# Will this change to a Trainium2 kernel pass its check?

The kernel runs 3 model parts in a row (f5, fnetb, gmlpl) on the 8 cores of one Trainium2 chip. It is written with Tile and Bass and kept as a source tree under src/, which a build step joins into one file. The check builds it, runs it in the instruction-level simulator with the race detector on, and compares the outputs with a reference. The source before the change passes.

## The change

~~~diff
--- a/src/f5/config.py
+++ b/src/f5/config.py
@@ -28,9 +28,9 @@
     ("condr", 256, "start", "f5_front"), ("cond_t", 512, "start", "f5_front"), ("cond_s", 512, "start", "f5_front"),
     ("cond_c", 32, "start", "f5_qkv"), ("bmod", 2048, "start", "f5_qkv"), ("mod_mine", 2048, "start", "f5_front"),
     ("mod_mine_b", 4096, "f5_mod", "f5_qkv"), ("vT0", 768, "f5_qkv", "f5_att"), ("vT1", 768, "f5_qkv", "f5_att"), ("mod_rows", 2048, "start", "f5_qkv"), ("mod_rest", 4096, "start", "f5_ffn"),
-    ("mod_c", 64, "f5_mod", "f5_qkv"), ("mod1", 32, "f5_mod", "f5_qkv"), ("mod0", 32, "f5_mod", "f5_qkv"),
+    ("mod_c", 32, "f5_mod", "f5_qkv"), ("mod1", 32, "f5_mod", "f5_qkv"), ("mod0", 32, "f5_mod", "f5_qkv"),
     ("x_st0", 96, "start", "f5_qkv"), ("x_st1", 96, "start", "f5_qkv"), ("x_mv0", 32, "start", "f5_qkv"), ("x_mv1", 32, "start", "f5_qkv"),
-    ("xhat0", 2048, "x0", "f5_mod"), ("xhat1", 2048, "x0", "f5_mod"), ("xT0", 6144, "x0", "f5_att"), ("xT1", 6144, "x0", "f5_att"),
+    ("xhat0", 2048, "x0", "f5_qkv"), ("xhat1", 2048, "x0", "f5_qkv"), ("xT0", 6144, "x0", "f5_att"), ("xT1", 6144, "x0", "f5_att"),
     ("bqkv", 768, "start", "f5_qkv"), ("c_q", 32, "f5_mod", "f5_qkv"), ("c_k", 32, "f5_mod", "f5_qkv"), ("c_v", 32, "f5_mod", "f5_att"),
     ("cs", 768, "start", "f5_qkv"), ("csT", 1536, "f5_mod", "f5_qkv"), ("rope", 768, "f5_mod", "f5_qkv"),
     ("rope_f", 1536, "start", "f5_qkv"), ("cosT", 1536, "f5_mod", "f5_qkv"), ("sinT", 1536, "f5_mod", "f5_qkv"),
@@ -51,7 +51,7 @@
     PLAN += norms.plan(f"ln_{_n}", _g.G, "f5_out", _b) + ffn.plan(_n, _w, 2 * _w, "f5_out", _b)
 for _g in range(3):
     PLAN += [(f"mix{_g}", 512, "f5_att", "f5_out"), (f"got{_g}", 512, "start", "f5_out" if _g else "f5_ffn")]
-PLAN += [(f"x{_i}", 2048, "start" if _i < 2 else "x0", "f5_mod") for _i in range(6)]
+PLAN += [(f"x{_i}", 2048, "x0" if _i else "start", "f5_qkv") for _i in range(6)]
 PLAN += [(f"wmod{_m}", 2048, "start" if _m < 2 else "x0", "f5_mod" if _m < 2 else "f5_qkv") for _m in range(6)]
 PLAN += [(f"w{_n}", 2048, "x0", "f5_qkv") for _n in "kqv"] + [(f"w{_n}_m{_i}", 1024, "f5_qkv", "f5_att") for _n in "kqv" for _i in range(2)]
 for _w in WEIGHTS:
--- a/src/f5/front.py
+++ b/src/f5/front.py
@@ -5,33 +5,27 @@
 def load(env, *tiles):
     for i in tiles:
         x = env.w.setdefault("x_tiles", {})[i] = env.sb(f"x{i}", [128, C.D])
-        env.stream.load(x, [(x[:], env.ins["f5_x"][128 * i:128 * i + 128, :])], env.nc.scalar if i == 1 else None, SHORT if i >= 3 else None)
-def statistics(env, i, st):
-    nc, x = env.nc, env.w["x_tiles"][i]
-    for u in range(2):
-        nc.vector.bn_stats(st[:, u, :], x[:, 512 * u:512 * u + 512])
-    mv = env.fp(f"x_mv{i % 2}", [128, 2])
-    nc.vector.bn_aggr(mv[:], st[:].rearrange("p a b -> p (a b)"))
-    norms.rstd(env, mv[:, 1:2])
-    return mv
-def turn(env, i, mv, xT):
-    nc = env.nc
-    xhat = env.sb(f"xhat{i % 2}", [128, C.D])
-    nc.vector.tensor_scalar(xhat[:], env.w["x_tiles"][i][:], mv[:, 0:1], mv[:, 1:2], ALU.subtract, ALU.mult)
-    ps = env.ps("x_t", 2 + i % 2, (128, 8, 128), BF)
-    for k in range(8):
-        nc.tensor.transpose(ps[:, k, :], xhat[:, k:C.D:8], env.consts.ident[:])
-    at = 128 * (i % 3)
-    nc.scalar.copy(xT[i // 3][:, :, at:at + 128], ps[:])
-def run(env, xT):
-    st = [env.fp(f"x_st{i}", [128, 3, 6]) for i in range(2)]
-    for tile in st:
-        norms.floor(env.nc, tile[:, 2, :], C.EPS * C.D)
-    mv = statistics(env, 0, st[0])
-    yield
-    for i in range(6):
-        ahead = statistics(env, i + 1, st[(i + 1) % 2]) if i < 5 else None
-        turn(env, i, mv, xT)
-        mv = ahead
-        yield
+        env.stream.load(x, [(x[:], env.ins["f5_x"][128 * i:128 * i + 128, :])], run=SHORT if i >= 3 else None)
+class Front:
+    def __init__(self, env, xT):
+        self.env, self.xT, self.mv = env, xT, {}
+        self.st = [env.fp(f"x_st{i}", [128, 3, 6]) for i in range(2)]
+        for tile in self.st:
+            norms.floor(env.nc, tile[:, 2, :], C.EPS * C.D)
+    def measure(self, i):
+        nc, x, st = self.env.nc, self.env.w["x_tiles"][i], self.st[i % 2]
+        for u in range(2):
+            nc.vector.bn_stats(st[:, u, :], x[:, 512 * u:512 * u + 512])
+        mv = self.mv[i] = self.env.fp(f"x_mv{i % 2}", [128, 2])
+        nc.vector.bn_aggr(mv[:], st[:].rearrange("p a b -> p (a b)"))
+        norms.rstd(self.env, mv[:, 1:2])
+    def turn(self, i):
+        env, nc, mv = self.env, self.env.nc, self.mv[i]
+        xhat = env.sb(f"xhat{i % 2}", [128, C.D])
+        nc.vector.tensor_scalar(xhat[:], env.w["x_tiles"][i][:], mv[:, 0:1], mv[:, 1:2], ALU.subtract, ALU.mult)
+        ps = env.ps("x_t", 2 + i % 2, (128, 8, 128), BF)
+        for k in range(8):
+            nc.tensor.transpose(ps[:, k, :], xhat[:, k:C.D:8], env.consts.ident[:])
+        at = 128 * (i % 3)
+        nc.scalar.copy(self.xT[i // 3][:, :, at:at + 128], ps[:])
 
--- a/src/f5/layer.py
+++ b/src/f5/layer.py
@@ -9,9 +9,11 @@
 from src.f5 import block, config as C, front, modulation, qkv, rope
 BIASES = {"bo": "f5_b_o", "bup": "f5_b_up", "bdown": "f5_b_down"}
 HEAD = [
-    ("start", "x", lambda env: front.load(env, 0)), ("start", "cond", modulation.load), ("start", "x", lambda env: front.load(env, 1)),
-    ("x0", "bmod", modulation.load_bias), ("x0", "m", lambda env: modulation.load_weights(env, 0, 1)), ("x0", "x", lambda env: front.load(env, 2, 3, 4)),
-    ("x0", "rope", rope.load), ("x0", "x", lambda env: front.load(env, 5)), *(("x0", n, lambda env, n=n: qkv.load(env, n)) for n in "kqv"),
+    ("start", "x", lambda env: front.load(env, 0)), ("start", "cond", modulation.load), ("start", "bmod", modulation.load_bias),
+    ("x0", "m", lambda env: modulation.load_weights(env, 1)), ("x0", "x", lambda env: front.load(env, 1)),
+    ("x0", "m", lambda env: modulation.load_weights(env, 0)), ("x0", "x", lambda env: front.load(env, 2, 3)),
+    ("x1", "x", lambda env: front.load(env, 4)), ("x1", "k", lambda env: qkv.load(env, "k")), ("x1", "rope", rope.load),
+    ("x1", "q", lambda env: qkv.load(env, "q")), ("x1", "x", lambda env: front.load(env, 5)), ("x1", "v", lambda env: qkv.load(env, "v")),
     ("x1", "bqkv", qkv.load_bias), ("x1", "m", lambda env: modulation.load_weights(env, 2, 5, 3, 4)), *C.WO.entries("f5_w_o"),
 ]
 def loads(rows, tables):
@@ -22,62 +24,64 @@
 def head(env, ex, heads):
     w = env.w
     q, k, v = heads
+    warm(env, 6, 6)
     qkv.fill(env, heads)
     modulation.clear(env, ex)
     xT = [env.sb(f"xT{u}", [128, 8, 384]) for u in range(2)]
-    stage, tables = front.run(env, xT), rope.tables(env, *w["rope"])
-    sc = modulation.silu_column(env, w["cond"], lambda: next(stage))
-    qkv.rows_of_ones(env, k)
+    norm = front.Front(env, xT)
+    sc = modulation.silu_column(env, w["cond"], lambda: norm.measure(0))
     product = modulation.Product(env, "mod_ps", 1, modulation.FIRST, turned=True)
     product.bias(w["bmod"])
-    rest = modulation.Rest(env, w["bmod"])
-    mine = modulation.first(env, product, sc, w["wmod"])
+    product.one(1)
+    warm(env, 2, 6)
+    mine, mm = modulation.first(env, product, sc, w["wmod"])
     rows = modulation.send(ex, mine)
+    env.stream.hold(mm)
     for name in ("x1", "f5_mod"):
         env.enter(name)
-    env.consts.pick(env)
-    warm(env, 2, 6)
-    next(stage)
+    tables, rest = rope.tables(env, *w["rope"]), modulation.Rest(env, w["bmod"])
+    norm.measure(1)
+    norm.turn(0)
+    warm(env, 4, 6)
+    norm.measure(2)
+    norm.turn(1)
+    warm(env, 4, 6)
+    norm.measure(3)
+    norm.turn(2)
     warm(env, 3, 6)
-    next(stage)
-    warm(env, 2, 6)
-    next(stage)
-    next(tables)
-    warm(env, 2, 6)
-    next(stage)
-    warm(env, 3, 6)
-    next(stage)
-    warm(env, 2, 6)
-    next(stage)
-    warm(env, 2, 6)
+    norm.measure(4)
     gain = modulation.gain_and_shift(env, rows)
     next(gain)
-    tables, (g1, m0) = run_to_end(tables), run_to_end(gain)
-    warm(env, 3, 6)
+    norm.turn(3)
+    next(tables)
+    g1, m0 = run_to_end(gain)
     wk = qkv.scale(env, "k", g1)
-    projection = qkv.Projection(env, xT, *tables)
+    norm.measure(5)
+    projection = qkv.Projection(env, xT, None, None)
     k0 = projection.begin(wk, 0, 384)
-    ck = qkv.column(env, "k", w["bqkv"], m0, 1)
+    projection.tables, projection.rope = run_to_end(tables)
+    norm.turn(4)
+    ck, cq, cv = (qkv.column(env, name, w["bqkv"], m0, 1) for name in "kqv")
+    wq = qkv.scale(env, "q", g1)
+    norm.turn(5)
+    q0 = projection.begin(wq, 0, 256)
+    projection.end(k0, ck, k)
+    values = qkv.Values(env, xT, v, qkv.scale(env, "v", g1), cv)
+    q1 = projection.begin(wq, 256, 512)
+    projection.end(q0, cq, q)
     for name in ("f5_front", "f5_qkv"):
         env.enter(name)
     k1 = projection.begin(wk, 384, 768)
-    projection.end(k0, ck, k)
-    wq = qkv.scale(env, "q", g1)
-    cq = qkv.column(env, "q", w["bqkv"], m0, 1)
-    q1 = projection.begin(wq, 256, 512)
+    projection.end(q1, cq, q)
+    values.first(2)
     projection.end(k1, ck, k)
     rest.weights(sc, w["wmod"])
     rest.take(env)
-    wv = qkv.scale(env, "v", g1)
-    values = qkv.Values(env, xT, v, wv, qkv.column(env, "v", w["bqkv"], m0, 1))
-    values.first(2)
     q2 = projection.begin(wq, 512, 768)
-    projection.end(q1, cq, q)
     rest = rest.send(env, ex)
-    q0 = projection.begin(wq, 0, 256)
-    projection.end(q2, cq, q)
     attention = Attention(env, *heads, values)
-    projection.end(q0, cq, q, attention.start)
+    projection.end(q2, cq, q, attention.start)
+    env.consts.pick(env)
     return attention, rest
 def run(env, ex):
     w = env.w
--- a/src/f5/modulation.py
+++ b/src/f5/modulation.py
@@ -1,6 +1,6 @@
 from concourse import mybir
 from src.common.env import ACT, ALU, BF
-FIRST, REST = (0, 1), ((2, 5), (3, 4))
+FIRST, REST = (1, 0), ((2, 5), (3, 4))
 def load(env):
     cond = env.sb("condr", [1, 128])
     env.stream.load(cond, [(cond[:], env.ins["f5_cond"][:, :])], env.nc.scalar)
@@ -37,7 +37,8 @@
         for j in range(4):
             out = self.ps[32 * j:32 * j + 32, :]
             out = out.rearrange("q (p k) -> q p k", k=4) if self.turned else out
-            self.nc.tensor.matmul(out, left(self.which[j // 2]), cut(right(j // 2), j % 2, self.turned), start=start, stop=not start)
+            mm = self.nc.tensor.matmul(out, left(self.which[j // 2]), cut(right(j // 2), j % 2, self.turned), start=start, stop=not start)
+        return mm
     def bias(self, b):
         self.add(lambda m: self.eighth[:, m:m + 1].to_broadcast([6, 32]), lambda i: b[:], True)
     def one(self, m):
@@ -45,12 +46,11 @@
             if self.which[j // 2] == m:
                 self.nc.tensor.matmul(self.ps[32 * j:32 * j + 32, :], self.eighth[0:1, 0:1].to_broadcast([1, 32]), self.ones[0:1, :], start=False, stop=False)
     def weights(self, sc, w):
-        self.add(lambda m: sc[:].to_broadcast([128, 32]), lambda i: w[self.which[i]][:], False)
+        return self.add(lambda m: sc[:].to_broadcast([128, 32]), lambda i: w[self.which[i]][:], False)
 def first(env, product, sc, w):
-    product.weights(sc, w)
-    mine = env.fp("mod_mine", [128, 512])
+    mine, mm = env.fp("mod_mine", [128, 512]), product.weights(sc, w)
     env.nc.scalar.copy(mine[:], product.ps[:])
-    return mine
+    return mine, mm
 def send(ex, mine):
     return ex.gather("mod_rows", mine[0:128:32, :], "R j c -> S (R j) c")
 def clear(env, ex):
@@ -77,17 +77,16 @@
 def pair(tile, i):
     both = tile[:, i, :].bitcast(BF)
     return both[:, 0:512], both[:, 512:1024]
-def vector(out, m):
-    return out[:].rearrange("p k (m h) -> p m h k", m=2)[:, m]
 def gain_and_shift(env, rows):
-    nc, both, ps = env.nc, env.fp("mod_c", [128, 4, 4]), env.ps("mod_c_ps", 1, (128, 4, 32))
+    nc, ps = env.nc, env.ps("mod_c_ps", 1, (128, 4, 32))
     for k in range(4):
         nc.tensor.transpose(ps[:, k, :], rows[:, k:512:4], env.consts.ident_f[0:32, 0:32])
     yield
-    nc.vector.tensor_reduce(both[:], ps[:].rearrange("p k (r j) -> p k j r", j=4), mybir.AxisListType.X, ALU.add)
-    g1, m0 = env.fp("mod1", [128, 8]), env.sb("mod0", [128, 8])
-    nc.vector.tensor_scalar(g1[:].rearrange("p (h k) -> p h k", h=2), vector(both, 1), 1.0, None, ALU.add)
-    nc.vector.tensor_copy(m0[:].rearrange("p (h k) -> p h k", h=2), vector(both, 0))
+    g1, shift, m0 = env.fp("mod1", [128, 8]), env.fp("mod_c", [128, 8]), env.sb("mod0", [128, 8])
+    turned = ps[:].rearrange("p k (r m h) -> p m h k r", m=2, h=2)
+    for i, vector in enumerate((g1, shift)):
+        nc.vector.tensor_reduce(vector[:].rearrange("p (h k) -> p h k", h=2), turned[:, i], mybir.AxisListType.X, ALU.add)
+    nc.scalar.copy(m0[:], shift[:])
     return g1, m0
 def spread_matmuls(env, ps, rest, group, which):
     n, w = group.rows, group.W
--- a/src/f5/qkv.py
+++ b/src/f5/qkv.py
@@ -27,10 +27,8 @@
     env.nc.vector.memset(v[:, :, :, 64:65], 1.0)
     for tile in (*k, *(t for head in q for t in head)):
         env.nc.vector.memset(tile[64:128, :], 0.0)
-def rows_of_ones(env, k):
     for tile in k:
-        for lo in (0, 384):
-            env.nc.scalar.copy(tile[64:65, lo:lo + 384], env.consts.ones[64:65, 0:384])
+        env.nc.gpsimd.memset(tile[64:65, :], 1.0)
 class Values:
     def __init__(self, env, xT, v, w, col):
         self.env, self.xT, self.v, self.w, self.col = env, xT, v, w, col
@@ -57,8 +55,8 @@
             mm = self.env.nc.tensor.transpose(ps[:, i, :], self.turned[i // 3][:, 128 * (i % 3):128 * (i % 3) + 128], self.env.consts.ident[:])
         return s.mark("pe", mm), lambda: self.env.nc.scalar.copy(self.v[:, :, :, 0:64], ps.rearrange("p i (h e) -> p i h e", h=2))
 class Projection:
-    def __init__(self, env, xT, cosT, sinT, rope):
-        self.env, self.nc, self.xT, self.tables, self.rope, self.n = env, env.nc, xT, (cosT, sinT), rope, 0
+    def __init__(self, env, xT, tables, rope):
+        self.env, self.nc, self.xT, self.tables, self.rope, self.n = env, env.nc, xT, tables, rope, 0
     def begin(self, w, lo, hi):
         i, self.n = self.n % 2, self.n + 1
         nc, ps, at = self.nc, self.env.ps(f"qk_ps{i}", 5 + i), lo
--- a/src/f5/rope.py
+++ b/src/f5/rope.py
@@ -29,8 +29,8 @@
     out = [env.sb(name, [128, C.T]) for name in ("cosT", "sinT")]
     for i in range(2):
         for u in range(2):
-            ps = env.ps(f"cs_{i}{u}", (5, 6, 7, 5)[2 * i + u])
+            ps = env.ps(f"cs_{i}{u}", (6, 7, 1, 3)[2 * i + u])
             nc.tensor.matmul(ps[:, 0:384], rope[0:64, 128 + 128 * i:256 + 128 * i], csT[:, 384 * u:384 * u + 384], start=True, stop=True)
             nc.scalar.copy(out[i][:, 384 * u:384 * u + 384], ps[:, 0:384])
-    return out[0], out[1], rope
+    return out, rope
 
--- a/src/schedule.py
+++ b/src/schedule.py
@@ -67,11 +67,11 @@
     next(gm)
     next(cold)
     folded.join("gate", w["gm_gate"][0])
+    folded.gate_bias(*w["gm_gate"], 7)
     next(hot)
     next(hot, None)
     f5.store_early(env, ex, ex.landed["h_all"])
     next(gm)
-    folded.gate_bias(*w["gm_gate"], 7)
     next(cold)
     next(gm)
     fnetb.store_set(env, ex, 1, ex.landed["side_got"])
~~~

## Review

The diff moves lifetimes in src/f5/config.py, reorders head in src/f5/layer.py and moves PSUM banks in src/f5/rope.py. Which sizes and phases does the unchanged config give its tiles?

~~~text
$ cat -n src/f5/config.py | sed -n '1,75p'
1	from src.common import ffn, norms
2	from src.common.cores import EIGHT
3	from src.common.env import BF, F32
4	from src.common.stream import Blocks
5	T, D, HID, HEADS, DH = 768, 1024, 2048, 2, 64
6	EPS = 1e-6
7	SHARDS = {
8	    "f5_cond": (None, EIGHT), "f5_w_mod": (EIGHT, None),
9	    "f5_w_q": (None, EIGHT), "f5_w_k": (None, EIGHT), "f5_w_v": (None, EIGHT),
10	    "f5_b_q": (EIGHT,), "f5_b_k": (EIGHT,), "f5_b_v": (EIGHT,),
11	}
12	class Group:
13	    def __init__(self, name, first, n_sets):
14	        self.name, self.first, self.n_sets = name, first, n_sets
15	        self.slots = 2 * n_sets
16	        self.rows = 32 * n_sets
17	        self.G = 128 // self.rows
18	        self.W = D // self.G
19	LATE, EARLY = Group("late", 1, 2), Group("early", 0, 1)
20	WO = Blocks("wo", 8, D, 4, "f5_mod", "f5_ffn")
21	WUP = Blocks("wup", 8, HID, 1, "f5_mod", "f5_early")
22	WDOWN = Blocks("wdown", 16, D, 4, "f5_front", "f5_early")
23	WEIGHTS = [WO, WUP, WDOWN]
24	BUFFERS = {"mod_rows": ([32, 512], F32), "mod_rest": ([128, 2, 512], F32), **{f"got{g}": ([128, 2, 128], BF) for g in range(3)},
25	           **{f"y{g}_all": ([128, 2, 768], BF) for g in (2, 1)}}
26	REST_BUFFERS = {"y_early_all": ([128, 2, 1024], BF), "y_late_end": ([128, 4, 256], BF)}
27	PLAN = [
28	    ("condr", 256, "start", "f5_front"), ("cond_t", 512, "start", "f5_front"), ("cond_s", 512, "start", "f5_front"),
29	    ("cond_c", 32, "start", "f5_qkv"), ("bmod", 2048, "start", "f5_qkv"), ("mod_mine", 2048, "start", "f5_front"),
30	    ("mod_mine_b", 4096, "f5_mod", "f5_qkv"), ("vT0", 768, "f5_qkv", "f5_att"), ("vT1", 768, "f5_qkv", "f5_att"), ("mod_rows", 2048, "start", "f5_qkv"), ("mod_rest", 4096, "start", "f5_ffn"),
31	    ("mod_c", 64, "f5_mod", "f5_qkv"), ("mod1", 32, "f5_mod", "f5_qkv"), ("mod0", 32, "f5_mod", "f5_qkv"),
32	    ("x_st0", 96, "start", "f5_qkv"), ("x_st1", 96, "start", "f5_qkv"), ("x_mv0", 32, "start", "f5_qkv"), ("x_mv1", 32, "start", "f5_qkv"),
33	    ("xhat0", 2048, "x0", "f5_mod"), ("xhat1", 2048, "x0", "f5_mod"), ("xT0", 6144, "x0", "f5_att"), ("xT1", 6144, "x0", "f5_att"),
34	    ("bqkv", 768, "start", "f5_qkv"), ("c_q", 32, "f5_mod", "f5_qkv"), ("c_k", 32, "f5_mod", "f5_qkv"), ("c_v", 32, "f5_mod", "f5_att"),
35	    ("cs", 768, "start", "f5_qkv"), ("csT", 1536, "f5_mod", "f5_qkv"), ("rope", 768, "f5_mod", "f5_qkv"),
36	    ("rope_f", 1536, "start", "f5_qkv"), ("cosT", 1536, "f5_mod", "f5_qkv"), ("sinT", 1536, "f5_mod", "f5_qkv"),
37	    ("rope_c0", 768, "f5_qkv", "f5_qkv"), ("rope_c1", 768, "f5_qkv", "f5_qkv"),
38	    ("rope_s0", 768, "f5_qkv", "f5_qkv"), ("rope_s1", 768, "f5_qkv", "f5_qkv"),
39	    *((f"q_a{_h}{_g}", 512, "x1", "f5_att") for _h in range(2) for _g in range(3)),
40	    ("k_a0", 1536, "x1", "f5_att"), ("k_a1", 1536, "x1", "f5_att"),
41	    ("v_a", 1568, "x1", "f5_att"), ("neg_m", 32, "f5_att", "f5_att"),
42	    ("p0", 9216, "f5_att", "f5_att"), ("p1", 9216, "f5_att", "f5_att"), ("rec", 64, "f5_att", "f5_att"), ("sent", 32, "f5_att", "f5_att"),
43	    ("y1_all", 3072, "start", "gm_in"), ("y2_all", 3072, "start", "gm_in"), ("y_late_end", 2048, "fn1_mix", "gm_in"), ("y_early_all", 4096, "fn1_mix", "gm_in"),
44	]
45	for _g, _b in ((LATE, "f5_ffn"), (EARLY, "f5_early")):
46	    _n, _w = _g.name, _g.W
47	    PLAN += [(f"gate_a_{_n}", 4 * _w, "f5_att", _b), (f"gate_f_{_n}", 4 * _w, "f5_att", _b), (f"scale_{_n}", 4 * _w, "f5_att", _b), (f"shift_{_n}", 4 * _w, "f5_att", _b), (f"x_{_n}", 2 * _w, "f5_qkv" if _g is LATE else "f5_sent", _b),
48	             (f"mixT_{_n}", 16 * _g.rows, "f5_out", "f5_out" if _g is LATE else "f5_ffn"), (f"tmp_{_n}", 4 * _w, "f5_out", _b),
49	             (f"x1_{_n}", 4 * _w, "f5_out", _b), (f"h_{_n}", 2 * _w, "f5_out", _b),
50	             (f"y_{_n}", 2 * _w if _g is LATE else 2 * D, "f5_ffn", "gm_in")]
51	    PLAN += norms.plan(f"ln_{_n}", _g.G, "f5_out", _b) + ffn.plan(_n, _w, 2 * _w, "f5_out", _b)
52	for _g in range(3):
53	    PLAN += [(f"mix{_g}", 512, "f5_att", "f5_out"), (f"got{_g}", 512, "start", "f5_out" if _g else "f5_ffn")]
54	PLAN += [(f"x{_i}", 2048, "start" if _i < 2 else "x0", "f5_mod") for _i in range(6)]
55	PLAN += [(f"wmod{_m}", 2048, "start" if _m < 2 else "x0", "f5_mod" if _m < 2 else "f5_qkv") for _m in range(6)]
56	PLAN += [(f"w{_n}", 2048, "x0", "f5_qkv") for _n in "kqv"] + [(f"w{_n}_m{_i}", 1024, "f5_qkv", "f5_att") for _n in "kqv" for _i in range(2)]
57	for _w in WEIGHTS:
58	    PLAN += _w.plan()
~~~

The diff moves the call of gate_bias in src/schedule.py. Which order of phases and layers does that file set?

~~~text
$ cat -n src/schedule.py | sed -n '1,80p'
1	from src.common import consts
2	from src.common.arena import Arena
3	from src.common.env import Env
4	from src.common.exchange import round_of
5	from src.common.order import run as run_to_end
6	from src.common.stream import Stream
7	from src.common.warm import warm
8	from src.f5 import config as f5_config, layer as f5
9	from src.fnetb import config as fnetb_config, layer as fnetb, mixing, tables as fnetb_tables
10	from src.gmlpl import config as gmlpl_config, layer as gmlpl, tables as gmlpl_tables
11	STAGES = ["start", "x0", "x1", "f5_mod", "f5_front", "f5_qkv", "f5_att", "f5_sent", "f5_out", "f5_norm", "f5_ffn",
12	          "fn0_mix", "fn0_ffn", "fn0_rest", "f5_early", "fn1_mix", "fn1_ffn", "fn1_early", "gm_in", "gm_mix", "gm_out", "end"]
13	LIMIT = 212800
14	def run(tc, ins, outs):
15	    plan = consts.PLAN + f5_config.PLAN + fnetb_config.PLAN + gmlpl_config.PLAN
16	    with tc.sbuf_pool(name="sbuf", bufs=1) as sbuf, tc.psum_pool(name="psum", bufs=1) as psum:
17	        env = Env(tc, ins, outs, Arena(sbuf, psum, plan, STAGES, LIMIT))
18	        env.stream = Stream(env)
19	        biases, norms = {**f5.BIASES, **fnetb.BIASES, **gmlpl.BIASES}, {**fnetb.NORM_ROWS, **gmlpl.NORM_ROWS}
20	        rows = [("f5_mod", name, lambda env, n=name: env.stream.row(n, env.ins[biases[n]])) for name in biases]
21	        rows += [("f5_qkv", f"row_{name}", lambda env, n=name: env.stream.row(n, env.ins[norms[n]])) for name in norms]
22	        late = [("f5_front", "late consts", lambda env: env.consts.late(env))]
23	        env.loads = f5.HEAD + f5.loads(rows, gmlpl.EARLY_LOADS) + late + fnetb.LOADS + gmlpl.LOADS + fnetb.LAST_LOADS
24	        with tc.manual_schedule():
25	            with round_of(env, {**f5_config.BUFFERS, **fnetb_config.FIRST_BUFFERS}) as ex:
26	                env.consts = consts.Consts(env, lambda: env.enter("start"))
27	                env.enter("x0")
28	                every, late, early = f5.run(env, ex)
29	                fillers = (lambda: (next(early), fnetb_tables.affine(env, 0, "b", (4, 0)), warm(env, 3),
30	                                    fnetb_tables.affine(env, 1, "a", (2, 3)), warm(env, 7)), lambda: env.enter("f5_early"))
31	                slot = lambda s: every[s // 2][:, s % 2, :]
32	                warm(env, 3, 3)
33	                begun = mixing.begin(env, 0, slot, every[1])
34	                x, complete = fnetb.first(env, ex, slot, [every[1], every[0]], (late, 64, 512), begun, fillers)
35	                early = run_to_end(early)
36	                begun, landed = mixing.begin(env, 1, x[0], x[1][0]), ex.landed["x1_all1"]
37	                complete()
38	                warm(env, 6)
39	            with round_of(env, {**f5_config.REST_BUFFERS, **fnetb_config.LAST_BUFFERS, **gmlpl_config.BUFFERS}) as ex:
40	                fnetb.resume(env, landed, "fn1_mix")
41	                for s in (0, 1):
42	                    f5.store_late(env, every, s)
43	                tail(env, ex, mixing.run(env, 1, *x, begun), every, late, early)
44	def tail(env, ex, x1, every, late, early):
45	    env.enter("fn1_ffn")
46	    folded, w = gmlpl_tables.Folded(env, 1), env.w
47	    w["folded"] = folded
48	    hot, cold = fnetb.last(env, ex, 1, x1, (0, 1, 2, 3, 4)), fnetb.last(env, ex, 0, x1, (5, 6, 0, 1, 5))
49	    next(hot)
50	    next(cold)
51	    f5.early_rows(env, early)
52	    fnetb.resume(env, ex.landed["m1_all1"], "fn1_early")
53	    warm(env, 4)
54	    fnetb_tables.affine(env, 1, "b", (3, 4))
55	    gmlpl_tables.norms(env, (5, 6))
56	    folded.scale("side", w["gm_side"][0])
57	    folded.join("side", w["gm_side"][0])
58	    folded.side_bias(*w["gm_side"], 3)
59	    warm(env, 8)
60	    next(hot)
61	    next(cold)
62	    f5.send_early(ex, early)
63	    fnetb.resume(env, ex.landed["m1_got1q0"], "gm_in")
64	    folded.scale("gate", w["gm_gate"][0], by_act=True)
65	    y1 = next(hot)
66	    gm = gmlpl.run(env, ex, y1, cold)
67	    next(gm)
68	    next(cold)
69	    folded.join("gate", w["gm_gate"][0])
70	    next(hot)
71	    next(hot, None)
72	    f5.store_early(env, ex, ex.landed["h_all"])
73	    next(gm)
74	    folded.gate_bias(*w["gm_gate"], 7)
75	    next(cold)
76	    next(gm)
77	    fnetb.store_set(env, ex, 1, ex.landed["side_got"])
78	    next(cold)
79	    next(gm)
80	    f5.send_late_end(ex, late)
~~~

The config holds PLAN, and src/schedule.py holds STAGES with LIMIT 212800. Hazards to test: lifetimes of x, xhat and bmod, PSUM banks 1, 3, 6 and 7, and tiles whose phase has ended. How does the arena place tiles and guard reuse?

~~~text
$ cat -n src/common/arena.py | sed -n '1,54p'
1	import random
2	from concourse import mybir
3	ALIGN = 32
4	BANK = 2048
5	SEEDS = 60
6	def haste(placed, at, size, a, b):
7	    cost = 0
8	    for lo, hi, x, y in placed:
9	        if lo < at + size and at < hi:
10	            gap = a - y if y < a else x - b
11	            cost += {1: 8, 2: 3, 3: 1}.get(gap, 0)
12	    return cost
13	def fit(plan, stages, order, limit):
14	    placed, out, total = [], {}, 0
15	    for i in order:
16	        name, size, first, last = plan[i]
17	        a, b = stages.index(first), stages.index(last)
18	        size, at = -(-size // ALIGN) * ALIGN, 0
19	        for lo, hi, x, y in sorted(placed):
20	            if x <= b and a <= y and lo < at + size and at < hi:
21	                at = hi
22	        if at + size > limit:
23	            return None
24	        total += haste(placed, at, size, a, b)
25	        placed.append((at, at + size, a, b))
26	        out[name] = at
27	    return total, out
28	def solve(plan, stages, limit):
29	    assert len({e[0] for e in plan}) == len(plan), "two entries share a name"
30	    assert all(stages.index(a) <= stages.index(b) for _, _, a, b in plan), "an entry ends before it starts"
31	    fits = []
32	    for seed in range(SEEDS):
33	        rnd = random.Random(seed)
34	        weight = [e[1] * (1 + (0.5 * rnd.random() if seed else 0)) for e in plan]
35	        fits.append(fit(plan, stages, sorted(range(len(plan)), key=lambda i: -weight[i]), limit))
36	    fits = [f for f in fits if f]
37	    assert fits, f"no fit within {limit}; bytes per stage: {peaks(plan, stages)}"
38	    return min(fits, key=lambda f: f[0])[1]
39	def peaks(plan, stages):
40	    return {s: sum(size for _, size, a, b in plan if stages.index(a) <= i <= stages.index(b)) for i, s in enumerate(stages)}
41	class Arena:
42	    def __init__(self, sbuf, psum, plan, stages, limit):
43	        self.sbuf, self.psum = sbuf, psum
44	        self.offsets = solve(plan, stages, limit)
45	        self.sizes = {name: size for name, size, _, _ in plan}
46	    def tile(self, name, shape, dtype):
47	        words = 1
48	        for n in shape[1:]:
49	            words *= n
50	        size = words * mybir.dt.size(dtype)
51	        assert size <= self.sizes[name], f"{name}: {size} bytes, {self.sizes[name]} planned"
52	        return self.sbuf.tile(shape, dtype, name=name, offset=self.offsets[name])
53	    def bank(self, name, first, shape=(128, 512), dtype=mybir.dt.float32):
54	        return self.psum.tile(list(shape), dtype, name=name, offset=first * BANK)
~~~

The arena gives each named tile an offset from the sizes and stage intervals of the plan, within the limit and over seeded orders, and a bank() tile a bank number without a check; the guard on reuse is not in these lines. Consts.pick moves to the end of head in the change. What does pick do, which tiles does it use and until which stage do they live?

~~~text
$ cat -n src/common/consts.py | sed -n '1,59p'
1	import numpy as np
2	from concourse import mybir
3	from src.common.env import ALU, F32
4	from src.common.stream import BIAS_BYTES
5	COLS = {"same4": (0, 128), "apart4": (128, 24)}
6	WIDTH = 152
7	PLAN = [
8	    ("eye", 512, "start", "end"), ("picks", 4 * WIDTH, "start", "end"), ("eighth", 32, "start", "f5_qkv"), ("sum4", 32, "start", "f5_ffn"), ("sum4_f", 32, "start", "f5_ffn"), ("ident", 256, "start", "end"), ("ones", 1024, "start", "end"),
9	    ("ones_f", 64, "start", "end"), ("zeros", 1024, "start", "end"), ("minus_half", 32, "start", "end"),
10	    ("fold_f", 256, "f5_front", "f5_ffn"), ("fold", 128, "f5_front", "end"), *((name, size, "start", "end") for name, size in BIAS_BYTES.items()),
11	]
12	def picks():
13	    p = np.arange(128)
14	    m = np.zeros((128, WIDTH), np.float32)
15	    m[:, 0:128] = p[:, None] % 32 == p[None, :] % 32
16	    m[:, 128:152] = np.repeat(p[:, None] // 32 == np.arange(4)[None, :], 6, axis=1)
17	    return m
18	class Consts:
19	    def __init__(self, env, urgent):
20	        nc = env.nc
21	        urgent()
22	        self.ident_f = env.fp("eye", [128, 128])
23	        nc.gpsimd.memset(self.ident_f[:], 1.0)
24	        nc.gpsimd.affine_select(self.ident_f[:], self.ident_f[:], [[-1, 128]], ALU.is_equal, 0.0, base=0, channel_multiplier=1)
25	        self.zeros = env.sb("zeros", [128, 512])
26	        nc.vector.memset(self.zeros[:], 0.0)
27	        env.bias = {name: env.sb(name, [65, size // 2]) for name, size in BIAS_BYTES.items()}
28	        self.table = nc.inline_tensor(picks(), name="picks")
29	        self.picks = env.fp("picks", [128, WIDTH])
30	        cut = {name: self.picks[:, lo:lo + width] for name, (lo, width) in COLS.items()}
31	        self.same_row, self.apart = cut["same4"], cut["apart4"].rearrange("p (g s) -> p g s", s=6)
32	        self.ones = env.sb("ones", [128, 512])
33	        nc.vector.memset(self.ones[:], 1.0)
34	        self.ones_f = env.sb("ones_f", [1, 16], F32)
35	        nc.vector.memset(self.ones_f[:], 1.0)
36	        self.minus_half = env.sb("minus_half", [128, 8], F32)
37	        nc.vector.memset(self.minus_half[:], -0.5)
38	        self.ident, self.eighth = env.sb("ident", [128, 128]), env.sb("eighth", [6, 6])
39	        self.sum4 = env.sb("sum4", [128, 4])
40	    def load_picks(self, env):
41	        env.stream.load(self.picks, [(self.picks[:], self.table[:, :])])
42	    def cast(self, env):
43	        env.nc.scalar.copy(self.ident[:], self.ident_f[:])
44	        env.nc.scalar.mul(self.eighth[:], self.ident_f[0:6, 0:6], 0.125)
45	    def pick(self, env):
46	        full = env.fp("sum4_f", [128, 4])
47	        env.nc.vector.tensor_reduce(full[:], self.ident_f[:].rearrange("p (r j) -> p j r", j=4), mybir.AxisListType.X, ALU.add)
48	        env.nc.vector.tensor_copy(self.sum4[:], full[:])
49	    def late(self, env):
50	        m = np.zeros((128, 2, 32), np.float32)
51	        for p in range(16):
52	            for q in range(2):
53	                m[p::16, q, 2 * p + q] = 1.0
54	        full = env.sb("fold_f", [128, 64], F32)
55	        env.stream.load(full, [(full[:], env.nc.inline_tensor(m.reshape(128, 64), name="fold_picks")[:, :])])
56	        self.fold = env.sb("fold", [128, 2, 32])
57	        return full
58	    def finish(self, env, full):
59	        env.nc.gpsimd.tensor_copy(self.fold[:].rearrange("p q m -> p (q m)"), full[:])
~~~

The first product and its order FIRST change in modulation.py. What does the unchanged file do with mod_rows, the exchange, the biases and Rest?

~~~text
$ cat -n src/f5/modulation.py | sed -n '1,80p'
1	from concourse import mybir
2	from src.common.env import ACT, ALU, BF
3	FIRST, REST = (0, 1), ((2, 5), (3, 4))
4	def load(env):
5	    cond = env.sb("condr", [1, 128])
6	    env.stream.load(cond, [(cond[:], env.ins["f5_cond"][:, :])], env.nc.scalar)
7	    return cond
8	def load_bias(env):
9	    b = env.sb("bmod", [6, 1024])
10	    env.stream.load(b, [(b[:], env.ins["f5_b_mod"].rearrange("(m n) -> m n", m=6))], env.nc.scalar)
11	    return b
12	def load_weights(env, *vectors):
13	    for m in vectors:
14	        w = env.w.setdefault("wmod", {})[m] = env.sb(f"wmod{m}", [128, 1024])
15	        env.stream.load(w, [(w[:], env.ins["f5_w_mod"][:, 1024 * m:1024 * m + 1024])])
16	def silu_column(env, cond, meanwhile):
17	    nc, k = env.nc, env.consts
18	    t, s = env.fp("cond_t", [1, 128]), env.fp("cond_s", [1, 128])
19	    nc.scalar.activation(t[:], cond[:], ACT.Tanh, scale=0.5)
20	    k.cast(env)
21	    nc.vector.scalar_tensor_tensor(s[:], t[:], 1.0, cond[:], ALU.add, ALU.mult)
22	    meanwhile()
23	    turned = env.ps("mod_t", 0, (128, 1))
24	    nc.tensor.transpose(turned[:], s[:], k.ident_f[0:1, 0:1])
25	    sc = env.sb("cond_c", [128, 1])
26	    nc.scalar.mul(sc[:], turned[:], 0.5)
27	    return sc
28	def cut(tile, half, turned):
29	    if turned:
30	        return tile.rearrange("q (p h k) -> q h p k", p=128, h=2)[:, half]
31	    return tile[:, 512 * half:512 * half + 512]
32	class Product:
33	    def __init__(self, env, name, bank, which, turned=False):
34	        self.nc, self.which, self.turned = env.nc, which, turned
35	        self.ps, self.eighth, self.ones = env.ps(name, bank), env.consts.eighth, env.consts.ones
36	    def add(self, left, right, start):
37	        for j in range(4):
38	            out = self.ps[32 * j:32 * j + 32, :]
39	            out = out.rearrange("q (p k) -> q p k", k=4) if self.turned else out
40	            self.nc.tensor.matmul(out, left(self.which[j // 2]), cut(right(j // 2), j % 2, self.turned), start=start, stop=not start)
41	    def bias(self, b):
42	        self.add(lambda m: self.eighth[:, m:m + 1].to_broadcast([6, 32]), lambda i: b[:], True)
43	    def one(self, m):
44	        for j in range(4):
45	            if self.which[j // 2] == m:
46	                self.nc.tensor.matmul(self.ps[32 * j:32 * j + 32, :], self.eighth[0:1, 0:1].to_broadcast([1, 32]), self.ones[0:1, :], start=False, stop=False)
47	    def weights(self, sc, w):
48	        self.add(lambda m: sc[:].to_broadcast([128, 32]), lambda i: w[self.which[i]][:], False)
49	def first(env, product, sc, w):
50	    product.weights(sc, w)
51	    mine = env.fp("mod_mine", [128, 512])
52	    env.nc.scalar.copy(mine[:], product.ps[:])
53	    return mine
54	def send(ex, mine):
55	    return ex.gather("mod_rows", mine[0:128:32, :], "R j c -> S (R j) c")
56	def clear(env, ex):
57	    for lo, hi in ((32, 64), (64, 128)):
58	        env.nc.gpsimd.memset(ex["mod_rest"][lo:hi], 0.0)
59	class Rest:
60	    def __init__(self, env, b):
61	        self.products = [Product(env, f"mod_ps_{i}", (4, 0)[i], which) for i, which in enumerate(REST)]
62	        for product in self.products:
63	            product.bias(b)
64	            product.one(4)
65	    def weights(self, sc, w):
66	        for product in self.products:
67	            product.weights(sc, w)
68	    def take(self, env):
69	        self.mine = env.fp("mod_mine_b", [128, 2, 512])
70	        for i, product in enumerate(self.products):
71	            env.nc.scalar.copy(pair(self.mine, i)[0], product.ps[:])
72	    def send(self, env, ex):
73	        for i, product in enumerate(self.products):
74	            high, low = pair(self.mine, i)
75	            env.nc.vector.tensor_tensor(low, product.ps[:], high, ALU.subtract)
76	        return ex.gather("mod_rest", self.mine[0:128:32, :, :], "R j b c -> S (R j) b c", 32)
77	def pair(tile, i):
78	    both = tile[:, i, :].bitcast(BF)
79	    return both[:, 0:512], both[:, 512:1024]
80	def vector(out, m):
~~~

Projection gets None tables at first in the changed head. When does qkv.py read the tables and which banks and tiles does it use?

~~~text
$ cat -n src/f5/qkv.py | sed -n '1,80p'
1	from src.common.env import ACT, ALU, BF
2	from src.f5 import config as C
3	def load(env, name):
4	    w = env.w[f"w{name}"] = env.sb(f"w{name}", [128, 8, 128])
5	    env.stream.load(w, [(w[:].rearrange("p k n -> p (k n)"), env.ins[f"f5_w_{name}"].rearrange("(p k) n -> p (k n)", k=8))])
6	def load_bias(env):
7	    b = env.sb("bqkv", [1, 384])
8	    env.stream.load(b, [(b[0:1, 128 * i:128 * i + 128], env.ins[f"f5_b_{name}"].rearrange("(a n) -> a n", a=1)) for i, name in enumerate("qkv")], env.nc.scalar)
9	    return b
10	def scale(env, name, g1):
11	    w, out = env.w[f"w{name}"], [env.sb(f"w{name}_m{i}", [128, 4, 128]) for i in range(2)]
12	    for k in range(8):
13	        env.nc.vector.tensor_scalar(out[k // 4][:, k % 4, :], w[:, k, :], g1[:, k:k + 1], None, ALU.mult)
14	    return out
15	def column(env, name, b, m0, bank):
16	    nc, at, ps, col = env.nc, 128 * "qkv".index(name), env.ps(f"c_ps_{name}", bank, (128, 1)), env.fp(f"c_{name}", [128, 1])
17	    nc.tensor.matmul(ps[:], b[0:1, at:at + 128], env.consts.ones[0:1, 0:1], start=True, stop=False)
18	    for k in range(8):
19	        nc.tensor.matmul(ps[:], env.w[f"w{name}"][:, k, :], m0[:, k:k + 1], start=False, stop=k == 7)
20	    nc.scalar.copy(col[:], ps[:])
21	    return col
22	def open_heads(env):
23	    q = [[env.sb(f"q_a{h}{g}", [128, 256]) for g in range(3)] for h in range(2)]
24	    return q, [env.sb(f"k_a{h}", [128, C.T]) for h in range(2)], env.sb("v_a", [128, 6, 2, 65])
25	def fill(env, heads):
26	    q, k, v = heads
27	    env.nc.vector.memset(v[:, :, :, 64:65], 1.0)
28	    for tile in (*k, *(t for head in q for t in head)):
29	        env.nc.vector.memset(tile[64:128, :], 0.0)
30	def rows_of_ones(env, k):
31	    for tile in k:
32	        for lo in (0, 384):
33	            env.nc.scalar.copy(tile[64:65, lo:lo + 384], env.consts.ones[64:65, 0:384])
34	class Values:
35	    def __init__(self, env, xT, v, w, col):
36	        self.env, self.xT, self.v, self.w, self.col = env, xT, v, w, col
37	        self.turned = [env.sb(f"vT{u}", [128, 384]) for u in range(2)]
38	    def project(self, ps, u):
39	        for k in range(8):
40	            mm = self.env.nc.tensor.matmul(ps[:, 0:384], self.w[k // 4][:, k % 4, :], self.xT[u][:, k, :], start=k == 0, stop=k == 7)
41	        return mm, lambda: self.env.nc.scalar.activation(self.turned[u][:], ps[:, 0:384], ACT.Identity, bias=self.col[:])
42	    def first(self, bank):
43	        self.project(self.env.ps("v_ps", bank), 0)[1]()
44	    def tiles(self):
45	        return [self.xT[1], self.v, *self.w, self.col, *self.turned]
46	    def second(self, s, ps):
47	        mm, self.take = self.project(ps, 1)
48	        self.multiplied = s.mark("pe", mm)
49	    def take_second(self, s):
50	        s.need("act", self.multiplied)
51	        self.taken = s.mark("act", self.take())
52	        return self.taken
53	    def turn(self, s, ps):
54	        s.need("pe", self.taken)
55	        ps = ps.bitcast(BF)[:, 0:768].rearrange("p (i n) -> p i n", i=6)
56	        for i in range(6):
57	            mm = self.env.nc.tensor.transpose(ps[:, i, :], self.turned[i // 3][:, 128 * (i % 3):128 * (i % 3) + 128], self.env.consts.ident[:])
58	        return s.mark("pe", mm), lambda: self.env.nc.scalar.copy(self.v[:, :, :, 0:64], ps.rearrange("p i (h e) -> p i h e", h=2))
59	class Projection:
60	    def __init__(self, env, xT, cosT, sinT, rope):
61	        self.env, self.nc, self.xT, self.tables, self.rope, self.n = env, env.nc, xT, (cosT, sinT), rope, 0
62	    def begin(self, w, lo, hi):
63	        i, self.n = self.n % 2, self.n + 1
64	        nc, ps, at = self.nc, self.env.ps(f"qk_ps{i}", 5 + i), lo
65	        while at < hi:
66	            u, first = divmod(at, 384)
67	            size = min(384 - first, hi - at)
68	            for k in range(8):
69	                nc.tensor.matmul(ps[:, at - lo:at - lo + size], w[k // 4][:, k % 4, :], self.xT[u][:, k, first:first + size], start=k == 0, stop=k == 7)
70	            at += size
71	        return i, ps, lo, hi
72	    def end(self, begun, col, out, meanwhile=lambda: None):
73	        i, ps, lo, hi = begun
74	        nc, n, ps2 = self.nc, hi - lo, self.env.ps(f"rot_ps{i}", (7, 3)[i])
75	        parts = [self.env.sb(f"rope_{name}{i}", [128, 384]) for name in "cs"]
76	        for part, table in zip(parts, self.tables):
77	            nc.vector.scalar_tensor_tensor(part[:, 0:n], ps[:, 0:n], col[:], table[:, lo:hi], ALU.add, ALU.mult)
78	        meanwhile()
79	        nc.tensor.matmul(ps2[:, 0:n], self.env.consts.ident[:], parts[0][:, 0:n], start=True, stop=False)
80	        nc.tensor.matmul(ps2[:, 0:n], self.rope[:, 0:128], parts[1][:, 0:n], start=False, stop=True)
~~~

The change moves the cs banks to 6, 7, 1 and 3. What does rope.py do and where does it yield?

~~~text
$ cat -n src/f5/rope.py | sed -n '1,35p'
1	import numpy as np
2	from src.common.env import BF
3	from src.f5 import config as C
4	def load(env):
5	    nc = env.nc
6	    m = np.zeros((128, 384), np.float32)
7	    for i in range(64):
8	        m[2 * i + 1, 2 * i], m[2 * i, 2 * i + 1] = -1.0, 1.0
9	    for e in range(128):
10	        m[(e % 64) // 2, 128 + e] = 1.0
11	        m[32 + (e % 64) // 2, 256 + e] = 1.0
12	    cs = env.sb("cs", [128, 2, 6, 32])
13	    env.stream.load(cs, [(cs[:, i], env.ins[name].rearrange("(p i) c -> p i c", i=6)) for i, name in enumerate(("f5_cos", "f5_sin"))])
14	    full, picks = env.fp("rope_f", [128, 384]), nc.inline_tensor(m, name="rope_picks")
15	    env.stream.load(full, [(full[:, 0:128], picks[:, 0:128]), (full[0:64, 128:384], picks[0:64, 128:384])])
16	    return full, cs
17	def tables(env, full, cs):
18	    nc = env.nc
19	    rope = env.sb("rope", [128, 384])
20	    nc.scalar.copy(rope[:, 0:128], full[:, 0:128])
21	    nc.scalar.copy(rope[0:64, 128:384], full[0:64, 128:384])
22	    ps = env.ps("cs_t", 5, (64, 6, 128), BF)
23	    for i in range(6):
24	        for j in range(2):
25	            nc.tensor.transpose(ps[32 * j:32 * j + 32, i, :], cs[:, j, i, :], env.consts.ident[:])
26	    csT = env.sb("csT", [64, C.T])
27	    nc.scalar.copy(csT[:].rearrange("c (p i) -> c p i", i=6), ps[:].rearrange("c i p -> c p i"))
28	    yield
29	    out = [env.sb(name, [128, C.T]) for name in ("cosT", "sinT")]
30	    for i in range(2):
31	        for u in range(2):
32	            ps = env.ps(f"cs_{i}{u}", (5, 6, 7, 5)[2 * i + u])
33	            nc.tensor.matmul(ps[:, 0:384], rope[0:64, 128 + 128 * i:256 + 128 * i], csT[:, 384 * u:384 * u + 384], start=True, stop=True)
34	            nc.scalar.copy(out[i][:, 384 * u:384 * u + 384], ps[:, 0:384])
35	    return out[0], out[1], rope
~~~

Tables() yields after csT; its unfinished half takes new banks. The new last projection is q2, where it was q0, with attention.start run inside it before the rotation. What does attention.start read, and in which group order?

~~~text
$ cat -n src/f5/attention.py | sed -n '1,80p'
1	from concourse import mybir
2	from src.common.env import ACT, ALU, F32
3	from src.common.section import Section
4	from src.common.warm import fill
5	from src.f5 import config as C
6	UNITS = [(h, g) for g in (1, 2, 0) for h in range(2)]
7	BUSY = {4: 0, 5: 1, 6: 2}
8	LAST_LATE = 3
9	def cols(q):
10	    return slice(q, 256, 2)
11	class Attention:
12	    def __init__(self, env, q, k, v, values):
13	        self.env, self.nc, self.q, self.k, self.v, self.values = env, env.nc, q, k, v, values
14	        self.neg, self.rec = env.sb("neg_m", [128, 12]), env.sb("rec", [128, 2, 2, 1], F32)
15	        self.p = [env.sb(f"p{h}", [128, 6, C.T]) for h in range(2)]
16	        self.out = {g: env.sb(f"mix{g}", [128, 2, 128]) for g in range(3)}
17	        self.s_ps = [env.ps(f"s_ps{i}", 2 * i, (128, 2, 512)) for i in range(2)]
18	        self.free = {}
19	        self.maxed, self.rowed, self.weighed, self.multiplied = {}, {}, {}, {}
20	        self.exps = 0
21	    def maximum(self, s, unit, j):
22	        (h, g), ps = UNITS[unit], self.s_ps[j]
23	        s.need("pe", self.free.get(f"s{j}"))
24	        for u in range(2):
25	            mm = self.nc.tensor.matmul(ps[:, u, 0:384], self.q[h][g][:, cols(j)], self.k[h][:, 384 * u:384 * u + 384], start=True, stop=True)
26	        s.need("dve", s.mark("pe", mm))
27	        at = 2 * unit + j
28	        red = self.nc.vector.tensor_reduce(self.neg[:, at:at + 1], ps[:, :, 0:384], mybir.AxisListType.XY, ALU.max, negate=True)
29	        self.free[f"s{j}"] = self.maxed[unit, j] = s.mark("dve", red)
30	    def append(self, s, unit):
31	        h, g = UNITS[unit]
32	        s.need("pe", self.maxed.get((unit, 0)), self.maxed.get((unit, 1)), self.free.get("m"))
33	        for j in range(2):
34	            mm = self.nc.tensor.matmul(self.m_ps[:, j, :], self.neg[:, 2 * unit + j:2 * unit + j + 1], self.env.consts.ident[:], start=True, stop=True)
35	        s.need("act", s.mark("pe", mm))
36	        row = self.q[h][g][64:65, :].rearrange("a (p q) -> a q p", q=2)
37	        self.free["m"] = self.rowed[unit] = s.mark("act", self.nc.scalar.copy(row, self.m_ps[:]))
38	    def weights(self, s, unit, tiles):
39	        h, g = UNITS[unit]
40	        tokens = slice(256 * g, 256 * g + 256)
41	        for i in tiles:
42	            b = self.exps % 2
43	            self.exps += 1
44	            s.need("pe", self.rowed[unit], self.free.get(f"e{b}"))
45	            for j in range(2):
46	                r = slice(128 * (i + j), 128 * (i + j) + 128)
47	                mm = self.nc.tensor.matmul(self.e_ps[b][:, j, :], self.k[h][:, r], self.q[h][g][:], start=True, stop=True)
48	            s.need("act", s.mark("pe", mm))
49	            exp = self.nc.scalar.activation(self.p[h][:, i:i + 2, tokens], self.e_ps[b][:], ACT.Exp, scale=0.125)
50	            self.free[f"e{b}"] = self.weighed[unit] = s.mark("act", exp)
51	    def product(self, s, unit):
52	        (h, g), ps = UNITS[unit], self.o_ps[:, 0:260].rearrange("p (q h e) -> p q h e", q=2, h=2)
53	        s.need("pe", self.weighed[unit], self.valued, self.free.get("o"))
54	        for j in range(2):
55	            for i in range(6):
56	                mm = self.nc.tensor.matmul(ps[:, j, h, :], self.p[h][:, i, 256 * g:256 * g + 256][:, cols(j)], self.v[:, i, h, :], start=i == 0, stop=i == 5)
57	        self.multiplied[unit] = s.mark("pe", mm)
58	    def finish(self, s, unit, out):
59	        ps = self.o_ps[:, 0:260].rearrange("p (q h e) -> p q h e", q=2, h=2)
60	        s.need("dve", self.multiplied[unit])
61	        s.need("dve", s.mark("dve", self.nc.vector.reciprocal(self.rec[:], ps[:, :, :, 64:65])))
62	        rec = self.rec[:].to_broadcast([128, 2, 2, 64])
63	        div = self.nc.vector.tensor_tensor(out[:].rearrange("p q (h e) -> p q h e", h=2), ps[:, :, :, 0:64], rec, ALU.mult)
64	        self.free["o"] = s.mark("dve", div)
65	        s.ready(self.free["o"], out)
66	    def close(self, s, unit):
67	        self.product(s, unit)
68	        h, g = UNITS[unit]
69	        if h == 1:
70	            self.finish(s, unit, self.out[g])
71	    def start(self):
72	        h, g = UNITS[0]
73	        with Section(self.env, "attention_0", [self.q[h][g], self.k[h], self.neg, *self.s_ps]) as s:
74	            for j in range(2):
75	                self.maximum(s, 0, j)
76	        self.free, self.maxed = {}, {}
77	    def run(self):
78	        env = self.env
79	        self.e_ps = [env.ps(f"e_ps{i}", 4 + i, (128, 2, 256)) for i in range(2)]
80	        self.m_ps, self.o_ps = env.ps("m_ps", 6, (1, 2, 128)), env.ps("o_ps", 7)
~~~

Attention.start reads q group 1 and k, which end(q1), end(k0) and end(k1) write before it, and q2 gets index 0, with its product in bank 5 and its rotation in bank 7. But Attention() allocates f5_att tiles before end(q2) reads f5_qkv tiles. What do the documentation pages say about tiles placed at an offset, their release and reuse?

~~~text
$ grep -rnE 'offset=|overlap|releas|tile_critical|manual_schedule' docs
(library or docs, not printed)
~~~

The grep pointed to docs/trainium-docs/programming-models/02-tile.md lines 29 to 54, where a first write orders tiles that overlap. What is the exact rule for a tile read after an overlapping one is allocated or written?

~~~text
$ cat -n docs/trainium-docs/programming-models/02-tile.md | sed -n '26,90p'
(library or docs, not printed)
~~~

Line 48 says that the first write of a tile placed by offset is held back until tiles written earlier on the same bytes are used for the last time. A last use that itself depends on that write would then likely close a cycle. The f5 entries live at f5_qkv now also include x0 to x5 and xhat. Which entries and buffers does the fnetb plan hold?

~~~text
$ grep -rnE 'PLAN|BUFFERS|^ +\(|^ +\*|Blocks\(|def plan|MINE|\"start\"|return \[' src/fnetb/config.py
5:T, D, HID, MINE = 512, 768, 3072, 384
11:COS_D = Blocks("cd", 6, D, 3, "f5_out", "fn1_mix")
12:SIN_D = Blocks("sd", 6, D, 3, ["f5_out", "f5_ffn"], "fn1_mix")
13:WUP = [Blocks(f"wup{s}", 6, MINE, 6, ("fn0_mix", "fn0_rest")[s], ("f5_early", "gm_mix")[s]) for s in range(2)]
14:WDOWN = [Blocks(f"wdown{s}", 3, D, 3, ("fn0_mix", "fn1_mix")[s], ("f5_early", "gm_mix")[s]) for s in range(2)]
17:FIRST_BUFFERS = {f"{name}{g}": GATHERED for g in (1, 0) for name in ("m0_all", "x1_all")}
18:LAST_BUFFERS = {f"{name}{g}": GATHERED for g in (1, 0) for name in ("m1_all", "y1_all")}
19:FIRST_BUFFERS |= {f"m0_got{g}q{q}": ([128, D], BF) for g in (1, 0) for q in range(2)}
20:LAST_BUFFERS |= {f"m1_got{g}q{q}": ([128, D], BF) for g in (1, 0) for q in range(2)}
21:PLAN = [
22:    ("ct_rows", 1024, "f5_out", "f5_ffn"), ("st_rows", 1024, "f5_out", "f5_ffn"), ("ct", 1024, "f5_out", "fn1_mix"), ("table", 32, "f5_att", "f5_att"),
23:    ("bup_c0", 32, "f5_ffn", "f5_early"), ("bup_c1", 32, "f5_ffn", "gm_mix"),
24:    ("x_next", 1536, "fn0_ffn", "fn1_mix"),
27:    PLAN += [(f"uT{_s}", 1536, ("f5_ffn", "f5_early")[_s], _m), (f"fn_tmp{_s}", 1536, _m, _m), (f"m_rows{_s}", 768, _m, _end), (f"m_out{_s}", 768, _m, _m)] + norms.plan(f"ln_a{_s}", G, _m, _m)
28:    PLAN += [(f"{_k}_a{_s}", 768, ("f5_ffn", "fn0_ffn")[_s], _m) for _k in "gb"] + [(f"{_k}_b{_s}", 384, ("fn0_ffn", "fn1_ffn")[_s], _end) for _k in "gb"]
31:        _first = "start" if _s == 0 else "fn1_mix"
33:        PLAN += [(f"m{_s}_all{_g}", 3072, _first, _b), *((f"m{_s}_got{_g}q{_q}", 1536, _first, _b) for _q in range(2)), (f"{_t}_xT", 3072, _a, _b),
34:                 (f"{_t}_hidT", 1536, _a, _b), *((f"{_t}_part{_q}", 1536, _a, _b) for _q in range(2)), (f"{_t}_tmp", 768, _a, _b)]
35:        PLAN += norms.plan(f"ln_b{_s}{_g}", 4, _a, _b)
37:    PLAN += [(f"x1_all{_g}", 3072, "start", "fn1_mix"), (f"fn0{_g}_rows", 1536, "fn0_ffn", "f5_early"), (f"fn1{_g}_rows", 1536, "fn1_ffn", "end"), (f"y1_all{_g}", 3072, "fn1_mix", "end")]
39:    PLAN += _w.plan()
~~~

The other plans must be added to the sum at f5_qkv. Which gmlpl entries are live from start through f5_qkv?

~~~text
$ cat -n src/gmlpl/config.py | sed -n '1,26p'
1	from src.common import norms
2	from src.common.cores import EIGHT
3	from src.common.env import BF, F32
4	from src.common.stream import Blocks
5	T, D, WIDE, MINE, INPUT = 256, 1024, 3072, 384, 768
6	EPS = 1e-5
7	SHARDS = {"gmlpl_g_s0": (EIGHT,), "gmlpl_b_s0": (EIGHT,), "gmlpl_w_out0": (EIGHT, None)}
8	WSIDE = Blocks("wside", 8, MINE, 8, "fn1_mix", "fn1_ffn")
9	WGATE = Blocks("wgate", 8, MINE, 8, "fn1_ffn", "gm_in")
10	WOUT = Blocks("wout", 3, D, 3, "fn1_ffn", "gm_out")
11	WEIGHTS = [WSIDE, WGATE, WOUT]
12	BUFFERS = {"h_all": ([128, 2, INPUT], BF), "side_got": ([96, 128], F32), **{f"gm_gotq{q}": ([128, D], BF) for q in range(2)}, "out_all": ([128, 2, D], BF)}
13	PLAN = [
14	    ("wpos", 1024, "f5_mod", "gm_mix"), ("wposT", 1024, "f5_ffn", "gm_out"), ("bpos", 512, "f5_mod", "gm_mix"),
15	    ("gm_gain", 32, "fn0_ffn", "gm_in"), ("gm_bias", 32, "fn0_ffn", "gm_in"), ("side_b", 1536, "fn1_ffn", "gm_in"),
16	    ("gate_b", 32, "gm_in", "gm_mix"), ("wside_m", 4608, "fn1_ffn", "gm_in"), ("wgate_m", 4608, "fn1_ffn", "gm_mix"), ("g_s", 768, "fn1_ffn", "gm_mix"),
17	    ("b_s", 768, "fn1_ffn", "gm_mix"), ("h_rows", 1536, "fn1_ffn", "gm_in"),
18	    ("h_all", 3072, "fn1_mix", "gm_in"), ("gm_xT", 3072, "gm_in", "gm_in"), ("side", 1536, "gm_in", "gm_mix"),
19	    ("side_st", 64, "gm_in", "gm_mix"), ("side_row", 512, "gm_in", "gm_mix"), ("side_eps", 32, "gm_in", "gm_mix"), ("side_got", 512, "fn1_mix", "gm_mix"),
20	    ("side_mv", 32, "gm_in", "gm_mix"), ("side_tmp", 1536, "gm_mix", "gm_mix"),
21	    ("side_n", 1536, "gm_mix", "gm_out"), ("gateT", 1536, "gm_in", "gm_out"), ("zT", 1536, "gm_mix", "gm_out"),
22	    *((f"gm2_part{_q}", 2048, "gm_out", "gm_out") for _q in range(2)), *((f"gm_gotq{_q}", 2048, "fn1_mix", "gm_out") for _q in range(2)), ("y2", 2048, "gm_out", "gm_out"),
23	    ("out_all", 4096, "fn1_mix", "end"),
24	] + norms.plan("ln_in", 4, "fn1_ffn", "gm_in")
25	for _w in WEIGHTS:
26	    PLAN += _w.plan()
~~~

fnetb adds 18432 bytes (x1_all 6144, m0 buffers 12288), gmlpl 1536, so f5_qkv carries about 211100 of 212800 bytes. Open: whether the packing at f5_qkv succeeds, and the bytes of neg_m. Does the changed kernel pass?

## Verdict

1. The change reorders loads and head, adds the gain's 1 in product.one(1), and keeps x and xhat to f5_qkv. The doc says a first write waits for the last use of tiles written earlier on its bytes; a last use that depends on that write would likely close a cycle.
2. The scaled k and q weights (wk_m, wq_m) are written before the last turn, wv_m, rope_c and rope_s after it; longer x and xhat lifetimes keep all of them off the bytes of x and xhat. wmod0 and wmod1 are read earlier.
3. Banks: k0 stays in 5 while cs takes 6, 7, 1, 3; turn(3), cs_11, turn(5), rot_ps1 use bank 3 in sequence. Projection indexes are k0 0, q0 1, q1 0, k1 1, q2 0, so q2 rotates in 7, outside s_ps banks 0 to 3.
4. attention.start reads q group 1 and k, written by end(q1), end(k0), end(k1).
5. FIRST (1, 0) puts the gain in rows j 0 and 1, as turned[:, 0] expects; 8 times 0.125 gives 1.
6. Open, heaviest: f5_qkv sums to about 211100 of 212800 bytes, and the packing was not computed; neg_m's bytes against rope tiles are also open. Both likely come out well, so the kernel likely passes.

Forecast: passes.

## The check

~~~text
tile_stack_f5_fnetb_gmlpl.py: 34 modules, 1803 lines
Relative error of output 0 in the simulator: 2.361e-03
Relative error of output 1 in the simulator: 4.540e-03
Relative error of output 2 in the simulator: 6.138e-03
1 passed
~~~

## What the pass rests on

The check passed, so the packing at f5_qkv and the bytes of neg_m came out without a fault, although their offsets were not computed. This patch puts cs_00 back in bank 5, where k0 waits for its rotation. Does the build refuse that cycle?

In the changed head, projection.begin(wk, 0, 384) writes qk_ps0 in bank 5 before the rest of rope.tables runs, and end(k0) reads it after. Bank 6 for cs_00 keeps the tables off k0. With cs_00 in bank 5, its first write must wait for both reads of k0 in end(k0). The first of them also takes cosT, whose first half is copied from cs_00. The two wait on each other, so Tile's scheduler should find a deadlock at the build.

~~~diff
--- a/src/f5/rope.py
+++ b/src/f5/rope.py
@@ -29,7 +29,7 @@
     out = [env.sb(name, [128, C.T]) for name in ("cosT", "sinT")]
     for i in range(2):
         for u in range(2):
-            ps = env.ps(f"cs_{i}{u}", (6, 7, 1, 3)[2 * i + u])
+            ps = env.ps(f"cs_{i}{u}", (5, 7, 1, 3)[2 * i + u])
             nc.tensor.matmul(ps[:, 0:384], rope[0:64, 128 + 128 * i:256 + 128 * i], csT[:, 384 * u:384 * u + 384], start=True, stop=True)
             nc.scalar.copy(out[i][:, 384 * u:384 * u + 384], ps[:, 0:384])
     return out, rope
~~~

Likely a deadlock at the build: Tile's scheduler should report that the tile cs_00 waits for the release of qk_ps0 in bank 5, and the 8 cores should never run.

~~~text
tile_stack_f5_fnetb_gmlpl.py: 34 modules, 1803 lines
E   concourse.bass_interp.DeadlockException: Deadlock detected!
E   Tile cs_00_533 (needed by I-534, InstMatmult from src/f5/rope.py:33) is waiting for a slot of tag 'offset=10240 bytes=2048 bufs=1 align_bytes=32' of pool 'psum' (bufs=1); all of that tag's slots are held by qk_ps0_522.
E   If the tiles on a line above must be live at the same time, raise bufs= for their tag or give some of them another tag.
E   If tiles on the same bytes must be live at the same time, give one of them other bytes, for example with offset= or a larger ring window.
Core 0 deadlocked waiting for tile slot cs_00_533 (space=PSUM, bytes=262144, tag=Some("offset=10240 bytes=2048 bufs=1 align_bytes=32_psum_98")) in I-534
(cores stuck: [0]; every core's waits and its program are in check.log)
1 failed
~~~

## Why

In the changed head of src/f5/layer.py, projection.begin writes qk_ps0 in bank 5 before rope.tables finishes, and end(k0) reads it later together with cosT, whose first half is copied from cs_00. The change places cs_00 in bank 6, and that kernel passed. With cs_00 alone moved to bank 5, Tile's scheduler refused the build: cs_00 waited for a slot held by qk_ps0. The runs do not isolate the other parts, such as the longer lifetimes of x and xhat, the hold on the loads or the moved gate_bias. Here cs_00 shared bank 5 with qk_ps0 and passed in the source before the change, which finished the tables before beginning that projection; with the projection begun first, cs_00 in bank 6 passed and in bank 5 deadlocked.

Read before the verdict: src/f5/config.py:1-75, src/schedule.py:1-80, src/common/arena.py:1-54, src/common/consts.py:1-59, src/f5/modulation.py:1-80, src/f5/qkv.py:1-80, src/f5/rope.py:1-35, src/f5/attention.py:1-80, docs/trainium-docs/programming-models/02-tile.md:26-90, src/gmlpl/config.py:1-26.
